# Will this change to a Trainium2 kernel pass its check?

The kernel runs 3 model parts in a row (whispd, granmoe, helium) on the 8 cores of one Trainium2 chip. It is written with Tile and Bass and kept as a source tree under src/, which a build step joins into one file. The check builds it, runs it in the instruction-level simulator with the race detector on, and compares the outputs with a reference. The source before the change passes.

## The change

~~~diff
--- a/src/common/exchange.py
+++ b/src/common/exchange.py
@@ -13,6 +13,11 @@
         inc = self.cc.remote_dma_broadcast_einops(dst, src, remote_sem=sems[ARRIVED], local_sem=sems[SENT], **pattern)
         own = self.k.nc.gpsimd.remote_dma_broadcast_local_sem_inc
         self.k.marks[name] = self.cc.wait_inc(sems[SENT], own, acquire_for_writing=[src], block_collective=True)
+        if name in ("mix1", "mix2", "low", "tokens"):
+            for i in range(7):
+                self.cc.wait_inc(sems[ARRIVED], 2, block_collective=True)
+            self.cc.wait_inc(sems[ARRIVED], 2, acquire=[dst], block_collective=True)
+            return
         self.cc.wait_inc(sems[ARRIVED], inc, acquire=[dst], block_collective=hold)
     def gather(self, name, src, pattern, hold=False):
         self.broadcast(name, src, hold, repeat=pattern)
--- a/src/whispd/loads.py
+++ b/src/whispd/loads.py
@@ -13,7 +13,7 @@
 def loads(k):
     w = {n: k.ins[f"whispd_w_{n}"] for n in ("q", "k", "v", "o", "ck", "cv")}
     x, mem = k.ins["whispd_x"], rows(k.ins["whispd_mem"])
-    inward, qk, _ = VECTORS
+    inward, qk, later = VECTORS
     yield Load("x2", x[:2 * LOW, :].rearrange("(i t) d -> t i d", i=2), slice(0, LOW))
     yield Load("x2", x[2 * LOW:, :].rearrange("(i t) d -> t i d", i=2), slice(LOW, HALF))
     yield from vectors.loads(k, inward)
@@ -31,8 +31,8 @@
     yield row(k, "cv")
     for part, src in zip("AB", heads(w["o"])):
         yield Load(f"wo{part}", src)
+    yield from vectors.loads(k, later)
 def second(k):
-    yield from vectors.loads(k, VECTORS[2])
     yield Load("wcq", rows(k.ins["whispd_w_cq"]))
     yield row(k, "co")
     for part, src in zip("AB", heads(k.ins["whispd_w_co"])):
~~~

## Review

The change splits one wait on the ARRIVED semaphore into eight waits of 2 for four names, and moves the vector loads of VECTORS[2] from second to the end of loads. What does the whole of src/common/exchange.py hold around that wait, and what are inc, hold and marks there?

~~~text
$ cat -n src/common/exchange.py | sed -n '1,60p'
1	from contextlib import contextmanager
2	from concourse import bass, mybir
3	from concourse.replica_groups import get_hbm_peer
4	from src.common.dt import GROUP
5	ARRIVED, SENT = range(2)
6	class Exchange:
7	    def __init__(self, k, cc, dsts):
8	        self.k, self.cc, self.dsts = k, cc, dsts
9	    def meet(self):
10	        self.cc.wait_entry_barrier(synchronizes=self.dsts)
11	    def broadcast(self, name, src, hold=False, **pattern):
12	        [dst], sems = self.dsts, self.cc.sems
13	        inc = self.cc.remote_dma_broadcast_einops(dst, src, remote_sem=sems[ARRIVED], local_sem=sems[SENT], **pattern)
14	        own = self.k.nc.gpsimd.remote_dma_broadcast_local_sem_inc
15	        self.k.marks[name] = self.cc.wait_inc(sems[SENT], own, acquire_for_writing=[src], block_collective=True)
16	        self.cc.wait_inc(sems[ARRIVED], inc, acquire=[dst], block_collective=hold)
17	    def gather(self, name, src, pattern, hold=False):
18	        self.broadcast(name, src, hold, repeat=pattern)
19	    def scatter(self, name, src, pattern, hold=False):
20	        self.broadcast(name, src, hold, rearrange=pattern)
21	    def to_pair(self, srcs, dsts, engines, turn):
22	        sems = self.cc.sems[2 * turn:2 * turn + 2]
23	        for arm in self.k.tc.SwitchCoreId([mybir.EngineType.Pool], n=128):
24	            peer = get_hbm_peer(arm.pa)
25	            self.cc.remote_dma_fused([
26	                bass.RemoteDMATransfer(
27	                    dma_engine_mask=mask & peer.peer_dma_mask,
28	                    srcs=[src],
29	                    dsts=[bass.Dst(dst, rid=peer.peer_routing_id, pnc=peer.peer_pid, write_sem=sems[ARRIVED].sem)],
30	                )
31	                for dst, src, mask in zip(dsts, srcs, engines, strict=True)
32	            ], local_sem=sems[SENT])
33	        self.cc.wait_inc(sems[ARRIVED], sum(e.bit_count() for e in engines), acquire=dsts)
34	    def pair_sent(self, name, srcs, engines, turn):
35	        n = sum(e.bit_count() for e in engines)
36	        self.k.marks[name] = self.cc.wait_inc(self.cc.sems[2 * turn + SENT], n, acquire_for_writing=srcs, block_collective=True)
37	@contextmanager
38	def opened(k, *dsts, stream=None, sends=1):
39	    with k.tc.collective(replica_groups=GROUP, shared_outs=list(dsts), sems=2 * sends, stream=stream) as cc:
40	        yield Exchange(k, cc, list(dsts))
~~~

What does the whole of src/whispd/loads.py hold, and in which order do the loads of the two generators stand before the change?

~~~text
$ cat -n src/whispd/loads.py | sed -n '1,60p'
1	from src.common import vectors
2	from src.common.stream import Gate, Load, pieces
3	from src.whispd.config import COLS, HALF, KT, LOW, VECTORS
4	def wide(w):
5	    return w[:, :].rearrange("(p c) n -> p c n", c=KT)
6	def rows(w):
7	    return w[:, :].rearrange("(k p) n -> p k n", p=128)
8	def row(k, name):
9	    return Load(f"b{name}_row", k.ins[f"whispd_b_{name}"][:].rearrange("(r c) -> r c", r=1))
10	def heads(w):
11	    w = w[:, :].rearrange("(g j) n -> j g n", j=COLS)
12	    return w[:128], w[128:]
13	def loads(k):
14	    w = {n: k.ins[f"whispd_w_{n}"] for n in ("q", "k", "v", "o", "ck", "cv")}
15	    x, mem = k.ins["whispd_x"], rows(k.ins["whispd_mem"])
16	    inward, qk, _ = VECTORS
17	    yield Load("x2", x[:2 * LOW, :].rearrange("(i t) d -> t i d", i=2), slice(0, LOW))
18	    yield Load("x2", x[2 * LOW:, :].rearrange("(i t) d -> t i d", i=2), slice(LOW, HALF))
19	    yield from vectors.loads(k, inward)
20	    yield Load("wq", wide(w["q"]))
21	    yield Gate("x")
22	    yield Load("wk", wide(w["k"]))
23	    yield from vectors.loads(k, qk)
24	    yield Load("wv", wide(w["v"]))
25	    yield row(k, "v")
26	    yield Load("mem0", mem[:, :3, :])
27	    yield Load("wck", wide(w["ck"]))
28	    yield Load("mem1", mem[:, 3:, :])
29	    yield row(k, "o")
30	    yield Load("wcv", wide(w["cv"]))
31	    yield row(k, "cv")
32	    for part, src in zip("AB", heads(w["o"])):
33	        yield Load(f"wo{part}", src)
34	def second(k):
35	    yield from vectors.loads(k, VECTORS[2])
36	    yield Load("wcq", rows(k.ins["whispd_w_cq"]))
37	    yield row(k, "co")
38	    for part, src in zip("AB", heads(k.ins["whispd_w_co"])):
39	        yield from pieces(f"wco{part}", src)
40	    yield row(k, "down")
41	    for n in ("up", "down"):
42	        yield from pieces(f"w{n}", rows(k.ins[f"whispd_w_{n}"]))
~~~

The diff names broadcast, gather, marks and hold in the exchange. Which lines across src/ call these, and under which names and patterns do the exchanges run?

~~~text
$ grep -rnE 'broadcast\(|gather\(|\.marks|hold=|scatter\(|wait_inc|ARRIVED|SENT' src
src/schedule.py:60:        x.gather("mix1", k["mix1"][:], "R p a t -> S p R a t")
src/schedule.py:85:        x.gather("mix2", k["mix2"][:], "R p a t -> S p R a t")
src/schedule.py:105:        x.gather("low", k["part"][:].rearrange("p c t -> p (c t)"), "R p n -> S p R n")
src/schedule.py:107:        x.gather("high", k["partb"][:].rearrange("p c t -> p (c t)"), "R p n -> S p R n")
src/schedule.py:130:        x.gather("tokens", k["y5"][:].rearrange("p c t -> p (c t)"), "R p n -> S p R n", hold=True)
src/schedule.py:132:        x.scatter("parts", k["yb"][:], "R (S t) d -> S (R t) d")
src/schedule.py:148:        x.gather("heads", k["hmix"][:], "R p n -> S p R n")
src/schedule.py:151:        x.gather("rows", k["y16"][:], "R t d -> S (R t) d")
src/schedule.py:158:        x.gather("out", k["hy"][:], "R b c -> S b R c")
src/common/ids.py:18:    k.nc.gpsimd.dma_start(out=k["place"][:], in_=table[bass.ds(k.ids.pool, 1), :].partition_broadcast(P))
src/common/ctx.py:8:        self.marks = {}
src/common/stream.py:24:                if one.mark not in k.marks:
src/common/stream.py:26:                self.held = k.marks[one.mark]
src/common/exchange.py:5:ARRIVED, SENT = range(2)
src/common/exchange.py:11:    def broadcast(self, name, src, hold=False, **pattern):
src/common/exchange.py:13:        inc = self.cc.remote_dma_broadcast_einops(dst, src, remote_sem=sems[ARRIVED], local_sem=sems[SENT], **pattern)
src/common/exchange.py:15:        self.k.marks[name] = self.cc.wait_inc(sems[SENT], own, acquire_for_writing=[src], block_collective=True)
src/common/exchange.py:16:        self.cc.wait_inc(sems[ARRIVED], inc, acquire=[dst], block_collective=hold)
src/common/exchange.py:17:    def gather(self, name, src, pattern, hold=False):
src/common/exchange.py:18:        self.broadcast(name, src, hold, repeat=pattern)
src/common/exchange.py:19:    def scatter(self, name, src, pattern, hold=False):
src/common/exchange.py:20:        self.broadcast(name, src, hold, rearrange=pattern)
src/common/exchange.py:29:                    dsts=[bass.Dst(dst, rid=peer.peer_routing_id, pnc=peer.peer_pid, write_sem=sems[ARRIVED].sem)],
src/common/exchange.py:32:            ], local_sem=sems[SENT])
src/common/exchange.py:33:        self.cc.wait_inc(sems[ARRIVED], sum(e.bit_count() for e in engines), acquire=dsts)
src/common/exchange.py:36:        self.k.marks[name] = self.cc.wait_inc(self.cc.sems[2 * turn + SENT], n, acquire_for_writing=srcs, block_collective=True)
src/whispd/cross_attn.py:25:                k.marks.setdefault("keys", mm)
src/whispd/cross_attn.py:34:        softmax.shift(k, st[:], k["diag2"][:, h:h + 1, :].to_broadcast([HALF, 4, HALF]), 128, start=True)
src/whispd/enter.py:24:        k.marks.setdefault("x", norms.row_stats(k, x[:, i, :], 2, st))
src/whispd/self_attn.py:17:    softmax.shift(k, st[:], k["diag1"][:, h:h + 1, :].to_broadcast([HALF, 2, HALF]), HALF, start=False)
src/granmoe/enter.py:21:    k.nc.vector.tensor_tensor(k["xgT"][:, tiles, tokens], x, g.rearrange("p (c o) -> p c o", o=1).to_broadcast(shape), ALU.mult)
src/helium/rope.py:10:    g.tensor_copy(twice, k["trig"][:].rearrange("k (i o) -> k i o", o=1).to_broadcast([2, 64, 2]))
src/helium/enter.py:8:    return ap.rearrange("p c (b o) -> p c b o", o=1).to_broadcast([p, c, b, G])
src/helium/enter.py:16:        gain = k.vec.cols("helium_g_a", h * UNIQUE, (h + 1) * UNIQUE).rearrange("p (c o) -> p c o", o=1).to_broadcast([128, UNIQUE, B])
~~~

src/schedule.py has the exchanges mix1, mix2, low and tokens, the original is a single wait for inc, and marks are read in src/common/stream.py. The hazards are the count inc against 16, the partial waits on the semaphore, and the slots of the moved loads. How do the first 80 lines of src/schedule.py order the loads and the exchanges?

~~~text
$ cat -n src/schedule.py | sed -n '1,80p'
1	from concourse.mybir import EngineType
2	from src.common import consts, ids, norms, stream, vectors, warm
3	from src.common.background import Background
4	from src.common.dt import ACT
5	from src.common.exchange import opened
6	from src.common.stream import Gate
7	from src.granmoe import config as gconfig, enter as genter, experts, loads as gloads, plan as gplan, result as gresult, select
8	from src.helium import attn, config as hconfig, enter as henter, loads as hloads, out as hout, past, plan as hplan, qkv as hqkv, rope
9	from src.whispd import config as wconfig, cross_attn, enter, ffn, loads as wloads, masks, memory, plan, qkv, result, self_attn
10	from src.whispd.config import LOW
11	from src.whispd.out_proj import Out
12	STAGES = ["w_in", "w_qkv", "w_self", "w_mix1", "w_out1", "w_cq", "w_cross", "w_mix2", "w_out2", "w_up", "w_down", "w_sum",
13	          "g_in", "g_exp", "g_mix", "h_in", "h_qkv", "h_attn", "h_mix", "h_out", "end"]
14	GROUPS = [*wconfig.VECTORS, *hconfig.VECTORS]
15	SHARDS = {**wconfig.SHARDS, **gconfig.SHARDS, **hconfig.SHARDS}
16	def bufs():
17	    small = [*consts.bufs("w_in", "end"), *ids.bufs("w_in", "end"), *vectors.bufs(GROUPS, "w_in", "h_in")]
18	    return [*small, *plan.BUFS, *gplan.BUFS, *hplan.BUFS]
19	def loads(k):
20	    yield from wloads.loads(k)
21	    yield Gate("keys")
22	    yield from wloads.second(k)
23	    for group in hconfig.VECTORS:
24	        yield from vectors.loads(k, group)
25	    yield from gloads.gates(k)
26	    yield from hloads.trig(k)
27	    yield from gloads.loads(k, "g0 u0 [mix2] d0 g1 u1 d1 g2 u2 [low] d2 g3 u3 d3")
28	    yield from hloads.past(k, "k")
29	    yield from hloads.weights(k, "qkv")
30	    yield from hloads.past(k, "v")
31	    yield from hloads.weights(k, "o")
32	def setup(k):
33	    k.ids = ids.Ids(k.nc)
34	    k.vec = vectors.Vectors(k, GROUPS)
35	    k.stream = stream.Stream(k, loads(k))
36	    k.stage("w_in")
37	    k.nc.scalar.preload_act_table_set(norms.TABLES)
38	    consts.make(k)
39	    ids.load(k)
40	    k.vec.widen(wconfig.VECTORS[0])
41	def late_setup(k):
42	    g = k.nc.gpsimd
43	    masks.run(k)
44	    qkv.clear_queries(k, "q")
45	    g.memset(k["kB"][64:, :], 0.0)
46	    qkv.set_ones(k, k["v1"])
47	    g.memset(k["pT1"][:, :, 96:], 0.0)
48	    qkv.set_ones(k, k["cv0"])
49	    for m in ("mix1", "mix2"):
50	        g.memset(k[m][64:, 1, :], 0.0)
51	    memory.twice(k)
52	def self_attention(k, bg):
53	    with opened(k, k["rx1"][:]) as x:
54	        late_setup(k)
55	        k.stage("w_qkv")
56	        qkv.run(k)
57	        k.stage("w_self")
58	        self_attn.run(k, bg)
59	        k.stage("w_mix1")
60	        x.gather("mix1", k["mix1"][:], "R p a t -> S p R a t")
61	def cross_attention(k, bg, pair, keys, values):
62	    bg.step(6)
63	    pair.to_pair(*keys, memory.ENGINES, 0)
64	    pair.pair_sent("keys", keys[0], memory.ENGINES, 0)
65	    qkv.clear_queries(k, "cq")
66	    k.nc.gpsimd.memset(k["pT2"][:, :, 96:], 0.0)
67	    def fill():
68	        k.vec.widen(wconfig.VECTORS[2], 6)
69	        bg.drain()
70	        pair.to_pair(*values, memory.ENGINES, 1)
71	        pair.pair_sent("values", values[0], memory.ENGINES, 1)
72	    k.stage("w_out1")
73	    out = Out(k, "bo_row")
74	    out.run("rx1", "woA", "woB", enter.own_rows(k), "x_1", "h2", "h2T", "whispd_g_c", "whispd_b_c", fill)
75	    with opened(k, k["rx2"][:]) as x:
76	        k.stage("w_cq")
77	        ffn.constants(k)
78	        cross_attn.queries(k)
79	        k.stage("w_cross")
80	        rope.prepare(k)
~~~

The grep showed marks read in src/common/stream.py at lines 24 and 26. How does that stream issue the loads, on which engines, and in which order do Gate and Load entries advance?

~~~text
$ cat -n src/common/stream.py | sed -n '1,75p'
1	from typing import NamedTuple
2	from src.common import order
3	RING = 24
4	class Load(NamedTuple):
5	    buf: str
6	    src: object
7	    part: object = slice(None)
8	def pieces(buf, src, width=256):
9	    for at in range(0, src.shape[2], width):
10	        cols = slice(at, at + width)
11	        yield Load(buf, src[:, :, cols], (slice(None), slice(None), cols))
12	class Gate(NamedTuple):
13	    mark: str
14	class Stream:
15	    def __init__(self, k, loads):
16	        self.k, self.loads, self.next, self.count = k, list(loads), 0, 0
17	        self.held = None
18	        self.sems = [k.tc.alloc_semaphore(f"load{i}") for i in range(RING)]
19	    def advance(self):
20	        k = self.k
21	        while self.next < len(self.loads):
22	            one = self.loads[self.next]
23	            if isinstance(one, Gate):
24	                if one.mark not in k.marks:
25	                    return
26	                self.held = k.marks[one.mark]
27	                self.next += 1
28	                continue
29	            if not k.arena.open(one.buf):
30	                return
31	            first = self.next
32	            while self.next < len(self.loads) and getattr(self.loads[self.next], "buf", None) == one.buf:
33	                self.next += 1
34	            self.issue(self.loads[first:self.next])
35	    def issue(self, parts):
36	        k, sem = self.k, self.sems[self.count % RING]
37	        self.count += 1
38	        tile = k[parts[0].buf]
39	        with k.tc.tile_critical(name=f"load_{parts[0].buf}", done={(sem, 16 * len(parts)): [tile[:]]}) as section:
40	            for one in parts:
41	                k.nc.sync.dma_start(out=tile[one.part], in_=one.src).then_inc(sem, 16)
42	        if self.held is not None:
43	            order.after(k, section, self.held, "loads wait for the exchange")
44	            self.held = None
~~~

The moved group is VECTORS[2], which loads.py imports from src/whispd/config.py. Which vectors does it hold?

~~~text
$ cat -n src/whispd/config.py | sed -n '1,60p'
1	from src.common.ids import SPLIT2, SPLIT4
2	from src.common.vectors import Group, Vec
3	T, D, S, HID = 192, 768, 1536, 3072
4	HALF = T // 2
5	LOW = 64
6	GROUPS, HEADS, E = 4, 3, 64
7	COLS = HEADS * E
8	KT = D // 128
9	LN_EPS = 1e-05
10	SCALE = 0.125
11	FF = HID // GROUPS
12	SHARDS = {
13	    **{f"whispd_w_{n}": (None, SPLIT4) for n in ("q", "k", "v", "cq", "ck", "cv", "up")},
14	    **{f"whispd_b_{n}": (SPLIT4,) for n in ("q", "k", "v", "cq", "ck", "cv", "up")},
15	    "whispd_w_down": (SPLIT4, None),
16	    "whispd_mem": (SPLIT2, None),
17	}
18	VECTORS = [
19	    Group("vec_in", tuple(Vec(f"whispd_{n}", D) for n in ("g_a", "b_a"))),
20	    Group("vec_qk", tuple(Vec(f"whispd_b_{n}", COLS, "r") for n in ("q", "k", "ck", "cq"))),
21	    Group("vec_w", tuple(Vec(f"whispd_{n}", D, "c") for n in ("g_c", "b_c", "g_m", "b_m", "b_up"))),
22	]
~~~

The vectors helper at src/common/vectors.py yields the moved loads. Which buffers does it name, and how do bufs and widen use them?

~~~text
$ cat -n src/common/vectors.py | sed -n '1,75p'
1	from typing import NamedTuple
2	from src.common.arena import Buf
3	from src.common.dt import BF16, F32, P
4	from src.common.stream import Load
5	class Vec(NamedTuple):
6	    name: str
7	    size: int
8	    major: str = "p"
9	    @property
10	    def tiles(self):
11	        return -(-self.size // P)
12	class Group(NamedTuple):
13	    name: str
14	    vecs: tuple
15	    @property
16	    def major(self):
17	        return self.vecs[0].major
18	    @property
19	    def columns(self):
20	        return sum(v.tiles for v in self.vecs)
21	    @property
22	    def staged(self):
23	        if self.major == "p":
24	            return (P, self.columns)
25	        return (self.columns, P) if self.major == "c" else (len(self.vecs), self.vecs[0].size)
26	def bufs(groups, first, last):
27	    for g in groups:
28	        yield Buf(g.name + "_b", g.staged, BF16, first, last)
29	        yield Buf(g.name, (P, g.columns), F32, first, last)
30	def loads(k, group):
31	    at = 0
32	    for i, v in enumerate(group.vecs):
33	        src = k.ins[v.name]
34	        if v.major == "p":
35	            yield Load(group.name + "_b", src[:].rearrange("(p c) -> p c", p=P), (slice(None), slice(at, at + v.tiles)))
36	        elif v.major == "c":
37	            yield Load(group.name + "_b", src[:].rearrange("(r c) -> r c", c=P), slice(at, at + v.tiles))
38	        else:
39	            yield Load(group.name + "_b", src[:].rearrange("(r c) -> r c", r=1), slice(i, i + 1))
40	        at += v.tiles
41	class Vectors:
42	    def __init__(self, k, groups):
43	        self.k, self.at = k, {}
44	        for g in groups:
45	            at = 0
46	            for i, v in enumerate(g.vecs):
47	                self.at[v.name] = (g.name, i, len(g.vecs)) if g.major == "r" else (g.name, at, 1)
48	                at += v.tiles
49	    def widen(self, group, bank=None):
50	        nc, b, out = self.k.nc, self.k[group.name + "_b"], self.k[group.name]
51	        if group.major == "p":
52	            nc.gpsimd.tensor_copy(out[:], b[:])
53	            return
54	        n, width = b.shape
55	        ident = self.k["ident"][:n, :n]
56	        t = self.k.banks.tile(bank, (P, group.columns), BF16, "vec_t")
57	        for c in range(-(-width // P)):
58	            w = min(P, width - c * P)
59	            nc.tensor.transpose(t[:w, c * n:(c + 1) * n], b[:, c * P:c * P + w], ident)
60	            nc.vector.tensor_copy(out[:w, c * n:(c + 1) * n], t[:w, c * n:(c + 1) * n])
61	    def col(self, name, i=0, rows=P):
62	        group, at, step = self.at[name]
63	        return self.k[group][:rows, at + i * step:at + i * step + 1]
64	    def cols(self, name, lo, hi):
65	        group, at, step = self.at[name]
66	        assert step == 1
67	        return self.k[group][:, at + lo:at + hi]
~~~

schedule.py line 17 and vectors.py showed vec_w_b living from w_in to h_in. A wait of 2 can be met by increments of different senders. Which lines of lib/concourse speak of a semaphore race or of a count that different increments can meet?

~~~text
$ grep -rnE '[Ss]emaphore race|SemaphoreRace|sem_race|can meet|different increments|[Aa]mbiguous' lib/concourse
(library or docs, not printed)
~~~

The grep for races also hit line 342 of cube_alltoall.py, in a comment that mentions a wait for a count. Which rule do the lines around it give?

~~~text
$ cat -n lib/concourse/kernels/custom_comms/cube_alltoall.py | sed -n '325,360p'
(library or docs, not printed)
~~~

The cube lines concern the order of rows within each phase of an all-to-all, with a reason given for 128 cores. For the load hazard, src/common/arena.py was named by the import in vectors.py. How does open refuse a buffer, and can vec_w_b being issued before the keys gate alter any later placement?

~~~text
$ cat -n src/common/arena.py | sed -n '1,75p'
1	from typing import NamedTuple
2	from src.common.dt import nbytes
3	LIMIT = 200 * 1024
4	STEP = 64
5	class Buf(NamedTuple):
6	    name: str
7	    shape: tuple
8	    dtype: object
9	    first: str
10	    last: str
11	def lay_out(bufs, stages):
12	    at = {s: i for i, s in enumerate(stages)}
13	    span = {b.name: (at[b.first], at[b.last], -(-nbytes(b.shape, b.dtype) // STEP) * STEP) for b in bufs}
14	    assert len(span) == len(bufs), "two buffers of one name"
15	    placed, offsets = [], {}
16	    for b in sorted(bufs, key=lambda b: (span[b.name][0] - span[b.name][1], -span[b.name][2])):
17	        first, last, size = span[b.name]
18	        assert first <= last, b
19	        busy = sorted((o, o + n) for o, n, f, l in placed if f <= last and first <= l)
20	        o = 0
21	        for lo, hi in busy:
22	            if o + size <= lo:
23	                break
24	            o = max(o, hi)
25	        placed.append((o, size, first, last))
26	        offsets[b.name] = o
27	    top = max(o + n for o, n, _, _ in placed)
28	    assert top <= LIMIT, f"SBUF plan takes {top} of {LIMIT} bytes"
29	    return offsets, top
30	class Arena:
31	    def __init__(self, pool, bufs, stages):
32	        self.pool, self.bufs, self.tiles = pool, {b.name: b for b in bufs}, {}
33	        self.at = {s: i for i, s in enumerate(stages)}
34	        self.now = 0
35	        self.offsets, self.top = lay_out(bufs, stages)
36	    def open(self, name):
37	        return self.at[self.bufs[name].first] <= self.now
38	    def __getitem__(self, name):
39	        b = self.bufs[name]
40	        assert self.at[b.first] <= self.now <= self.at[b.last], f"{name} is used outside its stages ({b.first} to {b.last})"
41	        if name not in self.tiles:
42	            self.tiles[name] = self.pool.tile(list(b.shape), b.dtype, name=name, offset=self.offsets[name])
43	        return self.tiles[name]
~~~

The arena lines place buffers by fixed stage spans, so the moved issue changes no offset. The rule for a wait that different increments can meet stays open, as does the value of inc. Eight senders' arrivals on one slot against seven waits for part of them weigh most. Does the check report those waits?

## Verdict

1. The change replaces the single ARRIVED wait (exchange.py line 16) for mix1, mix2, low and tokens by seven waits of 2 without acquire and one with it; it also moves the vec_w_b loads ahead of Gate("keys").
2. Loads: schedule.py lines 20 to 22 put that gate directly between the two generators, so the order of issues stays. stream.py lines 42 to 44 move the edge to wcq. arena.py lines 11 to 28 fix offsets by stage; vec_w_b lives from w_in to h_in (schedule.py line 17). Its sources are inputs. No placement changes.
3. Count: the eight waits sum to 8 x 2 = 16. The value of inc was not printed; 16 is likely, so the last wait likely covers all arrivals and the data. This stays open.
4. Semaphore: before, one wait took the total inc. Now seven waits stop at part of it, and unordered peers raise the same slot, so different increments can meet each. The detector's rule was not printed, so this stays open. It weighs most and likely comes out as a semaphore race.

Forecast: semaphore race.

## The check

~~~text
tile_stack_whispd_granmoe_helium.py: 47 modules, 1348 lines
E   concourse.bass_interp.WorkerRaceCondition: Worker process crashed during simulation: 2 (exit code 1), 3 (exit code 1), 4 (exit code 1), 5 (exit code 1), 8 (exit code 1)
E   Worker 2 raised bass_rust.SemaphoreRace: core 7 (I-459) increments semaphore 129:collective_4_88 from 2 to 4 and is ordered neither after Pool (I-465)'s wait for it >= 2 nor after core 1 (I-459) (incremented it to 2), which that wait counted: on hardware it may land first and be what that wait saw instead.
E   (The other workers' errors are in this exception's `raised`, and on stderr.)
1 failed
~~~

## Finding the cause

The check reported a SemaphoreRace on a wait of at least 2, met by core 1 or by core 7. The remaining question is whether one executing wait for the whole inc, in place of the eight partial ones, lets the changed kernel pass.

The message names semaphore 129:collective_4_88 on worker 2, which is core 1: its Pool wait I-465 for at least 2 was met by core 1's own increment to 2, while core 7's increment from 2 to 4 is ordered neither after that wait nor after core 1's increment. Each sender adds 2 there, so on hardware core 7 may land first and be what the wait saw. The added loop in src/common/exchange.py sets this off: seven calls of wait_inc(sems[ARRIVED], 2, block_collective=True) each stop at part of the total that unordered senders raise on one slot. The original line waited once for inc, the value returned by remote_dma_broadcast_einops for the whole set. The moved vector loads do not touch this semaphore.

~~~diff
--- a/src/common/exchange.py
+++ b/src/common/exchange.py
@@ -13,11 +13,7 @@
         inc = self.cc.remote_dma_broadcast_einops(dst, src, remote_sem=sems[ARRIVED], local_sem=sems[SENT], **pattern)
         own = self.k.nc.gpsimd.remote_dma_broadcast_local_sem_inc
         self.k.marks[name] = self.cc.wait_inc(sems[SENT], own, acquire_for_writing=[src], block_collective=True)
-        if name in ("mix1", "mix2", "low", "tokens"):
-            for i in range(7):
-                self.cc.wait_inc(sems[ARRIVED], 2, block_collective=True)
-            self.cc.wait_inc(sems[ARRIVED], 2, acquire=[dst], block_collective=True)
-            return
+        hold = hold or name in ("mix1", "mix2", "low", "tokens")
         self.cc.wait_inc(sems[ARRIVED], inc, acquire=[dst], block_collective=hold)
     def gather(self, name, src, pattern, hold=False):
         self.broadcast(name, src, hold, repeat=pattern)
~~~

The check likely passes: the four exchanges keep an executing Pool wait, now for the whole inc, which no proper subset of the senders can meet. The early vector loads stay. The risk left is another fault that the first race hid, likely in the order of Pool's work.

~~~text
tile_stack_whispd_granmoe_helium.py: 47 modules, 1344 lines
Relative error of output 0 in the simulator: 4.686e-03
Relative error of output 1 in the simulator: 4.886e-03
Relative error of output 2 in the simulator: 5.819e-03
1 passed
~~~

## Why

In src/common/exchange.py the change split the single ARRIVED wait of each of mix1, mix2, low and tokens into eight executing waits of 2. The check raised SemaphoreRace on semaphore 129:collective_4_88: core 7's increment from 2 to 4 was ordered neither after Pool's wait for at least 2 nor after core 1's increment, which that wait had counted, so core 7's might have landed first and met it instead. The output does not name the exchange. The fix put one executing wait for inc in place of the eight, left the moved vector loads alone, and the check passed.

In these runs, splitting a broadcast's arrivals into executing waits of 2, with senders' increments unordered, failed, while announcing the whole inc in one wait_inc held, before the change and in the version that passed.

Read before the verdict: src/common/exchange.py:1-60, src/whispd/loads.py:1-60, src/schedule.py:1-80, src/common/stream.py:1-75, src/whispd/config.py:1-60, src/common/vectors.py:1-75, lib/concourse/kernels/custom_comms/cube_alltoall.py:325-360, src/common/arena.py:1-75.
